# Will this change to a Trainium2 kernel pass its check?

The kernel runs 3 model parts in a row (eva02, sana, gemma270) on the 8 cores of one Trainium2 chip. It is written with Tile and Bass and kept as a source tree under src/, which a build step joins into one file. The check builds it, runs it in the instruction-level simulator with the race detector on, and compares the outputs with a reference. The source before the change passes.

## The change

~~~diff
--- a/src/eva02/own_norm.py
+++ b/src/eva02/own_norm.py
@@ -1,6 +1,6 @@
 import concourse.bass as bass
 from src.common.norm import RowNorm
-from src.common.ops import ADD, MULT
+from src.common.ops import ADD
 from src.common.warm import spin
 def loads(env, s, t, g):
     nc, c = env.nc, env.consts
@@ -12,12 +12,12 @@
     env.vec_n.load(s, nc.scalar, False)
     env.stream.pump(s, 1)
     x(nc.scalar, 2)
-    odd = nc.scalar.partition_id() % 2
+    odd = nc.gpsimd.partition_id() % 2
     for half in range(2):
         first = odd * 512 if half == 0 else 512 - odd * 512
         for i, n in enumerate(("cos", "sin")):
             src = g(n)[bass.ds(first, 512), :].rearrange("(t p) c -> p t c", p=128)
-            nc.scalar.dma_start(out=t["angles"][:, i, half * 4:half * 4 + 4], in_=src).then_inc(env.sem("angles"), 16)
+            nc.gpsimd.dma_start(out=t["angles"][:, i, half * 4:half * 4 + 4], in_=src).then_inc(env.sem("angles"), 16)
     x(nc.sync, 3)
     pid = nc.sync.partition_id()
     nc.sync.dma_start(out=t["x_own"][:], in_=g("x")[bass.ds(pid // 2 * 128, 128), :]).then_inc(env.sem("x_own"), 16)
@@ -50,20 +50,23 @@
     statistics(0)
     ready = c.cast(s)
     env.vec_n.transpose(s, c.ident, ready, 7)
-    weights(env, s, t)
+    biases(env, s, t)
     statistics(1)
+    gains(env, s, t, 0, 3)
     turn(0)
     statistics(2)
+    gains(env, s, t, 3, 5)
     turn(1)
     statistics(3)
+    gains(env, s, t, 5, 8)
     table(env, s, t, 0)
     turn(2)
     table(env, s, t, 1)
     turn(3)
     nc.scalar.preload_act_table_set("natural_log_exp_and_others")
-    spin(nc, s, ar, 6, c.ident, t["expand"][:, 0, 0:512], 8, [])
+    spin(nc, s, ar, 6, c.ident, t["expand"][:, 0, 0:512], 3, [])
     s.uses(t["x4"], t["xh"], t["x_own"], t["w_gain"], t["bias"], env.rows.tile, t["angles"], t["expand"], t["trig"], ar.pairs[3], ar.pairs[2])
-def weights(env, s, t):
+def biases(env, s, t):
     nc, ar, v, w = env.nc, env.arena, env.vec_n, env.stream.peek(0)
     s.dve.wait(s.dve, v.ready)
     b16 = s.dve.sig(nc.vector.tensor_copy(t["bias16"][:], v.cols[:, 8:16]))
@@ -75,11 +78,13 @@
     p = s.pe.sig(x)
     s.dve.wait(s.pe, p)
     s.dve.sig(nc.vector.tensor_tensor(out=t["bias"][:], in0=ar.bank(6)[:, 0:3], in1=v.cols[:, 16:19], op=ADD))
-    s.pool.wait_dma(*env.stream.landed(0))
-    s.pool.wait(s.dve, v.ready)
-    for i in (1, 0, 2):
-        s.pool.sig(nc.gpsimd.tensor_tensor(out=t["w_gain"][:, i], in0=w[:, i], in1=v.cols[:, 0:8].unsqueeze(2).to_broadcast([128, 8, 128]), op=MULT))
     s.uses(t["bias16"], env.stream.slot(0))
+def gains(env, s, t, k0, k1):
+    nc, v, w = env.nc, env.vec_n, env.stream.peek(0)
+    s.act.wait_dma(*env.stream.landed(0))
+    s.act.wait(s.dve, v.ready)
+    for k in range(k0, k1):
+        s.act.sig(nc.scalar.mul(t["w_gain"][:, :, k, :], w[:, :, k, :], v.cols[:, k:k + 1]))
 def expand(env, s, t):
     nc = env.nc
     s.pool.wait_dma(env.sem("angles"), 64)
~~~

## Review

The change moves the angles loads to the gpsimd queue, moves the w_gain products from gpsimd to the scalar engine in three parts, and cuts a spin count from 8 to 3. What does src/eva02/own_norm.py look like before the change, and which waits stand around these lines?

~~~text
$ cat -n src/eva02/own_norm.py | sed -n '1,80p'
1	import concourse.bass as bass
2	from src.common.norm import RowNorm
3	from src.common.ops import ADD, MULT
4	from src.common.warm import spin
5	def loads(env, s, t, g):
6	    nc, c = env.nc, env.consts
7	    x = lambda q, i: q.dma_start(out=t["x4"][:, i], in_=g("x")[i * 128:i * 128 + 128, :]).then_inc(env.sem(f"x{i}"), 16)
8	    nc.scalar.preload_act_table_set("abs_reciprocal_sqrt_and_small")
9	    x(nc.sync, 0)
10	    c.load(nc.scalar)
11	    x(nc.scalar, 1)
12	    env.vec_n.load(s, nc.scalar, False)
13	    env.stream.pump(s, 1)
14	    x(nc.scalar, 2)
15	    odd = nc.scalar.partition_id() % 2
16	    for half in range(2):
17	        first = odd * 512 if half == 0 else 512 - odd * 512
18	        for i, n in enumerate(("cos", "sin")):
19	            src = g(n)[bass.ds(first, 512), :].rearrange("(t p) c -> p t c", p=128)
20	            nc.scalar.dma_start(out=t["angles"][:, i, half * 4:half * 4 + 4], in_=src).then_inc(env.sem("angles"), 16)
21	    x(nc.sync, 3)
22	    pid = nc.sync.partition_id()
23	    nc.sync.dma_start(out=t["x_own"][:], in_=g("x")[bass.ds(pid // 2 * 128, 128), :]).then_inc(env.sem("x_own"), 16)
24	    env.vec_a.load(s, nc.sync, True)
25	    env.rows.load(nc.sync)
26	    env.vec_b.load(s, nc.sync, True)
27	def run(env, s, t, g):
28	    nc, ar, c = env.nc, env.arena, env.consts
29	    loads(env, s, t, g)
30	    c.start(s)
31	    norms, xh_read = {}, {}
32	    def statistics(i):
33	        norms[i] = RowNorm(env, s, ("e_a", "e_a2")[i % 2], 1e-6)
34	        s.dve.wait_dma(env.sem(f"x{i}"), 16)
35	        for h in range(2):
36	            norms[i].chunk(t["x4"][:, i, h * 512:h * 512 + 512])
37	        norms[i].finish()
38	    def turn(i):
39	        xh = t["xh"][:, i % 2]
40	        if i > 1:
41	            s.dve.wait(s.pe, xh_read[i - 2])
42	        s.pe.wait(*norms[i].apply(xh, t["x4"][:, i]))
43	        for k in range(8):
44	            v = nc.tensor.transpose(ar.bank16(i)[:, k * 128:k * 128 + 128], xh[:, k * 128:k * 128 + 128], c.ident)
45	        xh_read[i] = s.pe.sig(v)
46	        s.act.wait(s.pe, xh_read[i])
47	        a = s.act.sig(nc.scalar.copy(t[f"a{i}"][:].rearrange("p k c -> p (k c)"), ar.bank16(i)))
48	        s.hold(s.act, a, t[f"a{i}"], ar.pairs[i // 2])
49	    expand(env, s, t)
50	    statistics(0)
51	    ready = c.cast(s)
52	    env.vec_n.transpose(s, c.ident, ready, 7)
53	    weights(env, s, t)
54	    statistics(1)
55	    turn(0)
56	    statistics(2)
57	    turn(1)
58	    statistics(3)
59	    table(env, s, t, 0)
60	    turn(2)
61	    table(env, s, t, 1)
62	    turn(3)
63	    nc.scalar.preload_act_table_set("natural_log_exp_and_others")
64	    spin(nc, s, ar, 6, c.ident, t["expand"][:, 0, 0:512], 8, [])
65	    s.uses(t["x4"], t["xh"], t["x_own"], t["w_gain"], t["bias"], env.rows.tile, t["angles"], t["expand"], t["trig"], ar.pairs[3], ar.pairs[2])
66	def weights(env, s, t):
67	    nc, ar, v, w = env.nc, env.arena, env.vec_n, env.stream.peek(0)
68	    s.dve.wait(s.dve, v.ready)
69	    b16 = s.dve.sig(nc.vector.tensor_copy(t["bias16"][:], v.cols[:, 8:16]))
70	    s.pe.wait_dma(*env.stream.landed(0))
71	    s.pe.wait(s.dve, b16)
72	    for i in range(3):
73	        for k in range(8):
74	            x = nc.tensor.matmul(ar.bank(6)[:, i:i + 1], w[:, i, k, :], t["bias16"][:, k:k + 1], start=k == 0, stop=k == 7)
75	    p = s.pe.sig(x)
76	    s.dve.wait(s.pe, p)
77	    s.dve.sig(nc.vector.tensor_tensor(out=t["bias"][:], in0=ar.bank(6)[:, 0:3], in1=v.cols[:, 16:19], op=ADD))
78	    s.pool.wait_dma(*env.stream.landed(0))
79	    s.pool.wait(s.dve, v.ready)
80	    for i in (1, 0, 2):
~~~

Lines 78 to 80 show the pool engine waiting for the weights and for v.ready before the w_gain products, and line 65 lists w_gain among the uses. The listing shows w_gain used as a tile of the t dictionary without its allocation or reader. Where in src/ are w_gain, angles, trig and the expand tile allocated and read?

~~~text
$ grep -rnE 'w_gain|"angles"|"trig"|"expand"|"bias16"|own_norm' src
src/eva02/layer.py:1:from src.eva02 import attention, gate, hidden, mlp_in, own_norm
src/eva02/layer.py:6:        own_norm.run(env, s, t, g)
src/eva02/project.py:11:        self.w = t["w_gain"]
src/eva02/project.py:39:        a = s.pool.sig(nc.gpsimd.tensor_tensor(out=t["turn_a"][:, b], in0=raw, in1=t["trig"][:, 0, c5], op=MULT))
src/eva02/project.py:41:        m = s.dve.sig(nc.vector.tensor_tensor(out=t["turn_b"][:, b], in0=bank, in1=t["trig"][:, 1, c5], op=MULT))
src/eva02/plan.py:3:    "trig": ([128, 2, 1024], BF16, "work", 0),
src/eva02/plan.py:4:    "expand": ([128, 2, 1024], BF16, "work", 4096),
src/eva02/plan.py:5:    "angles": ([128, 2, 8, 32], BF16, "work", 8192),
src/eva02/plan.py:9:    "w_gain": ([128, 3, 8, 128], BF16, "work", 23552),
src/eva02/plan.py:17:    "bias16": ([128, 8], BF16, "work", 44064),
src/eva02/attention.py:64:    names = ("a0", "a1", "a2", "a3", "b0", "b1", "b2", "b3", "w_gain", "bias", "raw", "trig", "turn_a", "turn_b", "qk", "val", "probs", "m_row", "max_part", "max_neg", "max_t", "recip", "mix")
src/eva02/own_norm.py:20:            nc.scalar.dma_start(out=t["angles"][:, i, half * 4:half * 4 + 4], in_=src).then_inc(env.sem("angles"), 16)
src/eva02/own_norm.py:64:    spin(nc, s, ar, 6, c.ident, t["expand"][:, 0, 0:512], 8, [])
src/eva02/own_norm.py:65:    s.uses(t["x4"], t["xh"], t["x_own"], t["w_gain"], t["bias"], env.rows.tile, t["angles"], t["expand"], t["trig"], ar.pairs[3], ar.pairs[2])
src/eva02/own_norm.py:69:    b16 = s.dve.sig(nc.vector.tensor_copy(t["bias16"][:], v.cols[:, 8:16]))
src/eva02/own_norm.py:74:            x = nc.tensor.matmul(ar.bank(6)[:, i:i + 1], w[:, i, k, :], t["bias16"][:, k:k + 1], start=k == 0, stop=k == 7)
src/eva02/own_norm.py:81:        s.pool.sig(nc.gpsimd.tensor_tensor(out=t["w_gain"][:, i], in0=w[:, i], in1=v.cols[:, 0:8].unsqueeze(2).to_broadcast([128, 8, 128]), op=MULT))
src/eva02/own_norm.py:82:    s.uses(t["bias16"], env.stream.slot(0))
src/eva02/own_norm.py:85:    s.pool.wait_dma(env.sem("angles"), 64)
src/eva02/own_norm.py:86:    ex = t["expand"][:].rearrange("p i (t h j two) -> p i t h j two", t=8, h=2, j=32)
src/eva02/own_norm.py:89:            env.expanded = s.pool.sig(nc.gpsimd.tensor_copy(ex[:, i, :, h], t["angles"][:, i].unsqueeze(3).to_broadcast([128, 8, 32, 2])))
src/eva02/own_norm.py:94:        v = nc.tensor.transpose(ar.bank16(4 + i)[:, k * 128:k * 128 + 128], t["expand"][:, i, k * 128:k * 128 + 128], c.ident)
src/eva02/own_norm.py:96:    s.act.sig(nc.scalar.copy(t["trig"][:, i], ar.bank16(4 + i)))
~~~

The grep shows that src/eva02/project.py line 11 takes w_gain as its weights, and attention.py line 64 names it too. Does project.py make a wait, one on the pool or one on act, before its matmuls read w_gain?

~~~text
$ cat -n src/eva02/project.py | sed -n '1,80p'
1	from src.common.ops import ADD, FN, MULT
2	Q, K, V = 0, 1, 2
3	BANK = {(K, 0): 0, (K, 1): 1, (Q, 0): 2, (V, 0): 3, (Q, 1): 4, (V, 1): 5}
4	TURN = {(K, 0): 6, (K, 1): 7, (Q, 0): 6, (Q, 1): 7}
5	class Projections:
6	    def __init__(self, env, s, t):
7	        self.env, self.s, self.t = env, s, t
8	        self.nc, self.ar, self.c = env.nc, env.arena, env.consts
9	        self.raw, self.turned, self.free, self.read = {}, {}, {}, {}
10	        self.load, _ = env.stream.take(s)
11	        self.w = t["w_gain"]
12	    def matmuls(self, u, ks):
13	        i, ch = u
14	        for k in ks:
15	            for j in range(4):
16	                out = self.ar.bank(BANK[u])[:, j * 128:j * 128 + 128]
17	                v = self.nc.tensor.matmul(out, self.w[:, i, k, :], self.t[f"{'ab'[ch]}{j}"][:, k, :], start=k == 0 and j == 0, stop=k == 7 and j == 3)
18	        return v
19	    def finish(self, u, ks=range(8)):
20	        nc, s, (i, ch) = self.nc, self.s, u
21	        n = s.pe.sig(self.matmuls(u, ks))
22	        s.act.wait(s.pe, n)
23	        out = self.t["raw"][:, i, ch * 512:ch * 512 + 512]
24	        self.raw[u] = s.act.sig(nc.scalar.activation(out=out, in_=self.ar.bank(BANK[u]), func=FN.Identity, bias=self.t["bias"][:, i:i + 1], scale=1.0))
25	        self.read[u] = (s.act, self.raw[u])
26	        self.last = n
27	    def turn(self, u, on_pool=False):
28	        nc, s, t, (i, ch) = self.nc, self.s, self.t, u
29	        c5 = slice(ch * 512, ch * 512 + 512)
30	        bank, raw, b = self.ar.bank(TURN[u]), t["raw"][:, i, c5], len(self.turned) % 2
31	        s.pe.wait(s.act, self.raw[u])
32	        for w in self.free.get(TURN[u], []):
33	            s.pe.wait(*w)
34	        p = s.pe.sig(nc.tensor.matmul(bank, self.c.rot, raw, start=True, stop=True))
35	        s.pool.wait(s.act, self.raw[u])
36	        for w in self.free.get(("turn", b), []):
37	            s.pool.wait(*w)
38	            s.dve.wait(*w)
39	        a = s.pool.sig(nc.gpsimd.tensor_tensor(out=t["turn_a"][:, b], in0=raw, in1=t["trig"][:, 0, c5], op=MULT))
40	        s.dve.wait(s.pe, p)
41	        m = s.dve.sig(nc.vector.tensor_tensor(out=t["turn_b"][:, b], in0=bank, in1=t["trig"][:, 1, c5], op=MULT))
42	        self.free[TURN[u]] = [(s.dve, m)]
43	        lane, eng = (s.pool, nc.gpsimd) if on_pool else (s.dve, nc.vector)
44	        lane.wait(s.pool, a)
45	        lane.wait(s.dve, m)
46	        self.turned[u] = (lane, lane.sig(eng.tensor_tensor(out=t["qk"][:, i, c5], in0=t["turn_a"][:, b], in1=t["turn_b"][:, b], op=ADD)))
47	        self.free["turn", b] = [self.turned[u]]
48	    def values(self, ch, bank, free):
49	        nc, s, t = self.nc, self.s, self.t
50	        s.pe.wait(s.act, self.raw[V, ch])
51	        for w in free:
52	            s.pe.wait(*w)
53	        for j in range(4):
54	            col = ch * 512 + j * 128
55	            v = nc.tensor.transpose(self.ar.bank16(bank)[:, j * 128:j * 128 + 128], t["raw"][:, V, col:col + 128], self.c.ident)
56	        p = s.pe.sig(v)
57	        s.act.wait(s.pe, p)
58	        out = t["val"][:, ch * 4:ch * 4 + 4].rearrange("p a b -> p (a b)")
59	        self.read["val", ch] = (s.act, s.act.sig(nc.scalar.copy(out, self.ar.bank16(bank)[:, 0:512])))
~~~

The lines of own_norm use stream.pump, peek, landed and slot, whose definitions were not in those lines. Where are they defined, and who else calls them?

~~~text
$ grep -rnE 'def (pump|peek|landed|slot|uses|hold|sig|wait|wait_dma|spin|take|next|free)\b|stream\.' src
src/sana/layer.py:10:    env.stream.lift("states", s, s.pe, s.pe.n)
src/sana/layer.py:21:    env.stream.settle()
src/sana/layer.py:26:    env.stream.settle()
src/sana/layer.py:46:    env.stream.settle()
src/sana/layer.py:50:            env.stream.give(s, n, done[2])
src/sana/layer.py:62:    env.stream.settle()
src/sana/mlp.py:8:    loads = [env.stream.take(s) for _ in range(3)]
src/sana/mlp.py:16:        env.stream.give(s, n, p)
src/sana/mlp.py:38:            loads.append(env.stream.take(s))
src/sana/mlp.py:46:            env.stream.give(s, loads[k // 2][0], n)
src/sana/mlp.py:63:            loads.append(env.stream.take(s))
src/sana/enter.py:35:            load, w = env.stream.take(s)
src/sana/enter.py:42:            env.stream.give(s, load, done[-1] if u == 2 else s.pe.sig(v))
src/sana/attend.py:6:    loads = [env.stream.take(s) for _ in range(3)]
src/sana/attend.py:25:        env.stream.give(s, n, p)
src/common/rowbias.py:12:    def wait(self, s):
src/common/warm.py:1:def spin(nc, s, arena, bank, lhsT, rhs, n, ready):
src/common/stream.py:20:    def slot(self, n):
src/common/stream.py:32:    def pump(self, s, upto=None, after=None):
src/common/stream.py:50:    def peek(self, n):
src/common/stream.py:52:    def landed(self, n):
src/common/stream.py:54:    def take(self, s):
src/common/lanes.py:5:    def sig(self, inst):
src/common/lanes.py:9:    def wait(self, other, n):
src/common/lanes.py:13:    def wait_dma(self, sem, n):
src/common/lanes.py:21:    def hold(self, lane, n, *tensors):
src/common/lanes.py:26:    def uses(self, *tensors):
src/gemma270/layer.py:17:    env.stream.settle()
src/gemma270/mlp.py:20:    load, w = env.stream.take(s)
src/gemma270/mlp.py:28:    env.stream.give(s, load, done[1])
src/gemma270/mlp.py:37:    load, w = env.stream.take(s)
src/gemma270/mlp.py:43:    env.stream.give(s, load, p)
src/gemma270/project.py:17:    (a, wa), (b, wb), (c, wkv) = (env.stream.take(s) for _ in range(3))
src/gemma270/project.py:28:        env.stream.give(s, n, p_v)
src/gemma270/leave.py:6:    (a, wa), (b, wb) = env.stream.take(s), env.stream.take(s)
src/gemma270/leave.py:13:    env.stream.give(s, a, p)
src/gemma270/leave.py:14:    env.stream.give(s, b, p)
src/gemma270/cache.py:11:    load, w = env.stream.take(s)
src/gemma270/cache.py:25:    env.stream.give(s, load, p)
src/eva02/layer.py:12:    env.stream.settle()
(58 lines in all)
~~~

Lines 12 to 18 of project.py start the matmuls on w_gain with no wait, so the ordering must come from elsewhere. What do wait, sig, hold and uses in lanes.py do, and how does the boundary of a section order the engines?

~~~text
$ cat -n src/common/lanes.py | sed -n '1,80p'
1	from contextlib import contextmanager
2	class Lane:
3	    def __init__(self, eng, sem):
4	        self.eng, self.sem, self.n, self.seen = eng, sem, 0, {}
5	    def sig(self, inst):
6	        inst.then_inc(self.sem, 1)
7	        self.n += 1
8	        return self.n
9	    def wait(self, other, n):
10	        if n > self.seen.get(id(other), 0):
11	            self.seen[id(other)] = n
12	            self.eng.wait_ge(other.sem, n)
13	    def wait_dma(self, sem, n):
14	        self.eng.wait_ge(sem, n)
15	class Section:
16	    def __init__(self, nc, sems):
17	        self.pe, self.act, self.dve, self.pool = (
18	            Lane(e, s) for e, s in zip((nc.tensor, nc.scalar, nc.vector, nc.gpsimd), sems)
19	        )
20	        self.done, self.all, self.late, self.norm_read = {}, [], [], {}
21	    def hold(self, lane, n, *tensors):
22	        self.done.setdefault((lane.sem, n), []).extend(t[:] for t in tensors)
23	    def hold_all(self, waits, *tensors):
24	        for w in waits:
25	            self.hold(*w, *tensors)
26	    def uses(self, *tensors):
27	        self.all.extend(tensors)
28	    def close(self):
29	        for tensor, given in self.late:
30	            if not given():
31	                self.hold(self.pe, self.pe.n, tensor)
32	        lanes = [x for x in (self.pe, self.act, self.dve, self.pool) if x.n]
33	        for x in lanes:
34	            self.hold(x, x.n, *self.all)
35	        return self.done
36	class Lanes:
37	    def __init__(self, tc):
38	        self.tc = tc
39	        self.sets = [[tc.alloc_semaphore(f"{e}{i}") for e in ("pe", "act", "dve", "pool")] for i in range(2)]
40	        self.turn = 0
41	    @contextmanager
42	    def section(self, name):
43	        s = Section(self.tc.nc, self.sets[self.turn])
44	        self.turn ^= 1
45	        done = {}
46	        with self.tc.tile_critical(name=name, done=done):
47	            yield s
48	            done.update(s.close())
~~~

The grep shows stream.py with slot, pump, peek, landed and take at lines 20 to 54. How is slot reuse ordered, on which queue do the weight loads run, and does any wait depend on the pool lane?

~~~text
$ cat -n src/common/stream.py | sed -n '1,80p'
1	from src.common.arena import BF16, SLOTS, SLOT
2	class Load:
3	    def __init__(self, shape, parts):
4	        self.shape, self.parts = shape, parts
5	class Stream:
6	    def __init__(self, tc, arena):
7	        self.nc, self.arena = tc.nc, arena
8	        self.filled = [tc.alloc_semaphore(f"filled{i}") for i in range(SLOTS)]
9	        self.level = [0] * SLOTS
10	        self.slots = [arena.place(f"slot{i}", [128, SLOT // 2], BF16, "ring", i * SLOT) for i in range(SLOTS)]
11	        self.fences = {}
12	        self.loads, self.issued, self.taken, self.credit, self.target = [], 0, 0, {}, {}
13	    def add(self, loads):
14	        self.loads += loads
15	    def fence(self, name):
16	        self.fences[name] = len(self.loads)
17	    def lift(self, name, s, lane, count):
18	        del self.fences[name]
19	        self.pump(s, after=(lane, count))
20	    def slot(self, n):
21	        return self.slots[n % SLOTS]
22	    def view(self, n):
23	        shape = self.loads[n].shape
24	        size = 1
25	        for d in shape:
26	            size *= d
27	        flat = self.slot(n)[:, 0:size]
28	        if len(shape) == 1:
29	            return flat
30	        names = " ".join("abc"[:len(shape)])
31	        return flat.rearrange(f"p ({names}) -> p {names}", **dict(zip("abc", shape)))
32	    def pump(self, s, upto=None, after=None):
33	        if after:
34	            self.nc.sync.wait_ge(after[0].sem, after[1])
35	        while self.issued < min([upto or len(self.loads), len(self.loads), *self.fences.values()]):
36	            n = self.issued
37	            if n >= SLOTS:
38	                if n - SLOTS not in self.credit:
39	                    return
40	                lane, count = self.credit[n - SLOTS]
41	                if lane is not None:
42	                    self.nc.sync.wait_ge(lane.sem, count)
43	            view = self.view(n)
44	            for pick, src in self.loads[n].parts:
45	                self.nc.sync.dma_start(out=pick(view), in_=src).then_inc(self.filled[n % SLOTS], 16)
46	                self.level[n % SLOTS] += 16
47	            self.target[n] = self.level[n % SLOTS]
48	            s.hold(s.pe, max(s.pe.n, 1), self.slot(n))
49	            self.issued += 1
50	    def peek(self, n):
51	        return self.view(n)
52	    def landed(self, n):
53	        return self.filled[n % SLOTS], self.target[n]
54	    def take(self, s):
55	        n = self.taken
56	        self.taken += 1
57	        s.pe.wait_dma(self.filled[n % SLOTS], self.target[n])
58	        s.late.append((self.slot(n), lambda: n in self.credit))
59	        return n, self.view(n)
60	    def give(self, s, n, count):
61	        self.credit[n] = (s.pe, count)
62	        s.hold(s.pe, count, self.slot(n))
63	        self.pump(s)
64	    def settle(self):
65	        self.credit = {n: (None, 0) for n in self.credit}
66	def by_rows(src, k0, k1, pick=lambda v: v, cols=None, step=1):
67	    src = src[:, :] if cols is None else src[:, cols]
68	    out = []
69	    for k in range(k0, k1, step):
70	        n = min(step, k1 - k)
71	        part = src[k * 128:(k + n) * 128, :].rearrange("(k p) c -> p k c", k=n)
72	        out.append((lambda v, a=k - k0, b=k - k0 + n: pick(v)[:, a:b], part))
73	    return out
~~~

The own_norm listing uses env.vec_n with load, transpose, cols and ready from a file not shown yet. What do the vector loads, their cols tile and ready hold?

~~~text
$ grep -rnE 'vec_n|vec_a|\.cols|\.ready|class Vec|def transpose' src
src/sana/layer.py:16:    s.uses(env.consts.half, env.vec_b.cols, env.rows.tile)
src/sana/layer.py:44:        s.uses(t["h2T_s"], t["h2T_s_par"], env.vec_b.cols)
src/sana/enter.py:79:    s.uses(*(t[n] for n in ("xh_s", "kk", "vv", "bd", "part_in", "x2")), env.vec_b.cols, env.consts.half)
src/common/norm.py:23:        self.ready = s.act.sig(nc.scalar.activation(out=m["rs"][:], in_=m["mv"][:, 1:2], func=FN.Abs_reciprocal_sqrt, bias=self.eps, scale=1.0))
src/common/norm.py:26:        s.dve.wait(s.act, self.ready)
src/common/norm.py:27:        s.norm_read[self.site] = (s.act, self.ready)
src/common/vectors.py:2:class Vectors:
src/common/vectors.py:10:        self.cols = arena.place(name + "_cols", [128, 128], F32, "consts", at)
src/common/vectors.py:24:    def transpose(self, s, ident, ready, bank):
src/common/vectors.py:30:        s.uses(self.rows, self.cols)
src/common/vectors.py:31:        self.ready = s.dve.sig(self.nc.vector.tensor_copy(self.cols[:, 0:self.n], ps))
src/common/vectors.py:32:        return self.ready
src/common/vectors.py:34:        return self.cols[:, self.col[key] + k:self.col[key] + k + 1]
src/common/env.py:13:        self.vec_n = Vectors(tc, arena, "vec_n", 3392, [("e_" + n, e(n)) for n in ("g_a", "b_a", "b_q", "b_k", "b_v")])
src/common/env.py:14:        self.vec_a = Vectors(tc, arena, "vec_a", 1856, [("e_" + n, e(n)) for n in ("g_m", "b_m", "g_hid", "b_hid")]
src/gemma270/hand.py:12:    nc, v, c = env.nc, env.vec_a, env.consts
src/gemma270/hand.py:13:    one = v.cols[:, v.col["g_g_a"]:v.col["g_g_a"] + 20]
src/gemma270/hand.py:20:        lo_hi = v.cols[:, at:at + 2].unsqueeze(1).to_broadcast([128, n_h, 2])
src/gemma270/hand.py:22:        mul(t["turn_c"][:, 1, heads, 0:1], v.cols[:, at + 1:at + 2].unsqueeze(1).to_broadcast([128, n_h, 1]), v("g_sin"), -1.0)
src/gemma270/hand.py:23:        mul(t["turn_c"][:, 1, heads, 1:2], v.cols[:, at:at + 1].unsqueeze(1).to_broadcast([128, n_h, 1]), v("g_sin"))
src/gemma270/hand.py:28:    s.uses(v.cols, t["turn_c"], t["mask"], t["k_new"])
src/gemma270/layer.py:15:        s.uses(*(t[x] for x in names.split()), env.vec_a.cols, env.consts.half, env.consts.small, *pairs)
src/gemma270/layer.py:23:        s.uses(*(t[x] for x in "x2_all sq r_m h_n h2_g ge hid_g part".split()), env.vec_a.cols, env.consts.half, env.consts.small, *pairs[1:3])
src/gemma270/layer.py:27:        s.uses(*(t[x] for x in "parts y_sum sq r_m h_n x2_all out_T out_g".split()), env.vec_a.cols, env.consts.half, env.consts.small, pairs[3])
src/gemma270/mlp.py:5:    nc, v, x = env.nc, env.vec_a, t["x2_all"]
src/gemma270/mlp.py:10:    g = v.cols[:, v.col["g_g_m"]:v.col["g_g_m"] + 5]
src/gemma270/mlp.py:47:    nc, ar, v, y = env.nc, env.arena, env.vec_a, t["y_sum"]
src/gemma270/mlp.py:58:    g = v.cols[:, v.col["g_g_m2"]:v.col["g_g_m2"] + 5].unsqueeze(2)
src/gemma270/project.py:8:    nc, x, v = env.nc, tokens(t), env.vec_a
src/gemma270/project.py:12:    g = v.cols[:, v.col["g_g_a"]:v.col["g_g_a"] + 5].unsqueeze(2)
src/gemma270/leave.py:17:    nc, ar, v = env.nc, env.arena, env.vec_a
src/gemma270/leave.py:23:    g = v.cols[:, v.col["g_g_a2"]:v.col["g_g_a2"] + 5].unsqueeze(2)
src/eva02/scores.py:24:        self.ready = s.dve.sig(nc.vector.tensor_scalar(out=t["max_neg"][:, :, i4].rearrange("p h i -> p i h"), in0=t["max_t"][:], scalar1=-1.0, scalar2=None, op0=MULT))
src/eva02/scores.py:29:        s.pe.wait(s.dve, self.ready)
src/eva02/hidden.py:18:    nc, v, hid, h = env.nc, env.vec_a, t["hid"][:, tile], []
src/eva02/hidden.py:63:    s.uses(env.consts.half, env.vec_a.cols)
src/eva02/own_norm.py:12:    env.vec_n.load(s, nc.scalar, False)
src/eva02/own_norm.py:24:    env.vec_a.load(s, nc.sync, True)
src/eva02/own_norm.py:52:    env.vec_n.transpose(s, c.ident, ready, 7)
src/eva02/own_norm.py:67:    nc, ar, v, w = env.nc, env.arena, env.vec_n, env.stream.peek(0)
(50 lines in all)
~~~

The change moves the angles loads onto gpsimd; the lines so far show pool work in project.py and, at own_norm lines 85 and 89, the angles wait and the copies. Which lines of src/ use gpsimd, the pool lane, partition_id or the angles semaphore?

~~~text
$ grep -rnE 'gpsimd|s\.pool|partition_id|sem\("angles|def sem\b' src
src/sana/enter.py:59:    s.pe.wait(s.pool, s.pool.n)
src/sana/enter.py:71:    s.pool.wait(s.pe, last[1])
src/sana/enter.py:72:    s.pool.sig(nc.gpsimd.memset(t["vv"][:, :, 32:33], 1.0))
src/sana/enter.py:73:    s.pool.sig(nc.gpsimd.memset(t["bd"][:], 0.0))
src/common/outputs.py:12:            nc.gpsimd.dma_start(out=self.out[0:128, :], in_=self.tile[:, 0:self.width])
src/common/outputs.py:13:            nc.gpsimd.dma_start(out=self.out[128:1024, :], in_=self.rows[128:1024, :])
src/common/lanes.py:18:            Lane(e, s) for e, s in zip((nc.tensor, nc.scalar, nc.vector, nc.gpsimd), sems)
src/common/env.py:22:    def sem(self, name):
src/gemma270/hand.py:14:    n = s.pool.sig(nc.gpsimd.tensor_scalar(out=one, in0=one, scalar1=1.0, scalar2=None, op0=ADD))
src/gemma270/hand.py:15:    mul = lambda out, a, b, k=1.0: s.pool.sig(nc.gpsimd.tensor_scalar(out=out, in0=a, scalar1=b, scalar2=k, op0=MULT, op1=MULT))
src/gemma270/hand.py:16:    s.pool.wait(s.pool, n)
src/gemma270/hand.py:26:        s.pool.sig(nc.gpsimd.tensor_scalar(out=t["mask"][:, 4 * b:4 * b + 4], in0=col, scalar1=30000.0, scalar2=-30000.0, op0=MULT, op1=ADD))
src/gemma270/hand.py:27:    n = s.pool.sig(nc.gpsimd.memset(t["k_new"][:], 0.0))
src/eva02/mixing.py:8:        self.odd = env.nc.vector.partition_id() % 2
src/eva02/project.py:35:        s.pool.wait(s.act, self.raw[u])
src/eva02/project.py:37:            s.pool.wait(*w)
src/eva02/project.py:39:        a = s.pool.sig(nc.gpsimd.tensor_tensor(out=t["turn_a"][:, b], in0=raw, in1=t["trig"][:, 0, c5], op=MULT))
src/eva02/project.py:43:        lane, eng = (s.pool, nc.gpsimd) if on_pool else (s.dve, nc.vector)
src/eva02/project.py:44:        lane.wait(s.pool, a)
src/eva02/own_norm.py:15:    odd = nc.scalar.partition_id() % 2
src/eva02/own_norm.py:20:            nc.scalar.dma_start(out=t["angles"][:, i, half * 4:half * 4 + 4], in_=src).then_inc(env.sem("angles"), 16)
src/eva02/own_norm.py:22:    pid = nc.sync.partition_id()
src/eva02/own_norm.py:78:    s.pool.wait_dma(*env.stream.landed(0))
src/eva02/own_norm.py:79:    s.pool.wait(s.dve, v.ready)
src/eva02/own_norm.py:81:        s.pool.sig(nc.gpsimd.tensor_tensor(out=t["w_gain"][:, i], in0=w[:, i], in1=v.cols[:, 0:8].unsqueeze(2).to_broadcast([128, 8, 128]), op=MULT))
src/eva02/own_norm.py:85:    s.pool.wait_dma(env.sem("angles"), 64)
src/eva02/own_norm.py:89:            env.expanded = s.pool.sig(nc.gpsimd.tensor_copy(ex[:, i, :, h], t["angles"][:, i].unsqueeze(3).to_broadcast([128, 8, 32, 2])))
src/eva02/own_norm.py:92:    s.pe.wait(s.pool, env.expanded)
~~~

Vectors ends cols on DVE with v.ready, and own_norm.py calls expand at line 49, before weights at line 53. What do the docs say on DMAs started from gpsimd and on the done mapping of tile_critical?

~~~text
$ grep -rnE '[Gg]p[Ss]imd.*(DMA|dma|drain|port)|(DMA|dma).*([Gg]p[Ss]imd|SWDGE)|SWDGE|done=' docs
(library or docs, not printed)
~~~

The docs grep pointed to lines 169 to 200 of docs/trainium-docs/engines/05-dma-engines.md, where Pool keeps a count of the semaphores that its software DMAs signal. What does that page ask of the angles semaphore and its release?

~~~text
$ cat -n docs/trainium-docs/engines/05-dma-engines.md | sed -n '167,204p'
(library or docs, not printed)
~~~

The lines show that attention's matmuls read w_gain with no wait of their own, so it is left to the section's close, which holds the listed tiles at the last count of each lane that has signalled, to order act's products. What do the docs say about a done mapping's tensors, and about mixed engine and DMA writers of a semaphore inside tile_critical?

~~~text
$ grep -rnE tile_critical docs
(library or docs, not printed)
~~~

By the DMA page, a semaphore that the kernel itself puts on a gpsimd DMA starts its count from 0, and until it is released the permitted changes are those of software-DGE DMAs sharing one queue_num and of inc_swdge_sem calls for that same queue; the angles semaphore appears in src/ at own_norm lines 20 and 85 alone. The docs grep pointed to lines 118 to 140 of docs/trainium-docs/programming-models/02-tile.md: what does done demand there?

~~~text
$ cat -n docs/trainium-docs/programming-models/02-tile.md | sed -n '116,160p'
(library or docs, not printed)
~~~

The Tile page says, for a section with done=, that code after it whose order hangs on how the body used a listed tile is held until that tile's semaphore value, and that a tile with more than one key counts as finished once every one of them is reached. The open points are the ACT function that mul lowers to and the bodies of arena.place, scores.py and mixing.py. Do these make the run fail?

## Verdict

1. The change moves four angles DMAs from scalar to gpsimd, moves the w_gain products from pool to act in column groups 0-2, 3-4 and 5-7, and cuts the final spin to 3.
2. Angles: own_norm.py line 85 still waits for 64 (4 x 16) on pool before lines 86-89 read. loads precedes expand, so Pool issues the DMAs before that wait. The grep shows the semaphore at lines 20 and 85, so the DMA page's stray-increment rule is met.
3. Product inputs: pool waited at lines 78-79 for load 0 and v.ready; gains puts both waits on act. Scale is column k, as in the old broadcast; the eight columns are covered once, and cols is F32.
4. Readers of w_gain: project.py lines 12-18 have no wait. Line 65 lists w_gain, slot(0) is listed at line 82, vectors.py line 30 lists cols, and lanes.py lines 32-34 hold each at act's final count. By the done= rules of 02-tile.md, code after the section whose order hangs on how the body used a listed tile is held until that tile's value (line 153), and a tile with more than one key until every one of them is reached (line 147). This weighs most and closes, also for the slot 0 refill.
5. Deadlock: act waits for a sync-queue load and a DVE copy, neither needing the later act work. turn's act counts are taken in program order. env.expanded precedes the removed pool work.
6. Open: the ACT function behind mul, and arena.place, scores.py and mixing.py, unread; likely harmless.

Forecast: passes.

## The check

~~~text
tile_stack_eva02_sana_gemma270.py: 42 modules, 1732 lines
Relative error of output 0 in the simulator: 4.780e-03
Relative error of output 1 in the simulator: 4.270e-03
Relative error of output 2 in the simulator: 5.753e-03
1 passed
~~~

## What the pass rests on

The run passed with relative errors of 4.780e-03, 4.270e-03 and 5.753e-03. A removed wait on angles could show as a race or as an unwritten read. Where in lib/concourse are the race detector's and the uninitialized-read checks made?

~~~text
$ grep -rnE 'RaceCondition|uninitialized|potentially conflicting' lib/concourse
(library or docs, not printed)
~~~

The earlier grep put the angles wait at line 85 of the old file, and the changed file has shifted lines. Where does the wait stand now, and does anything else stand between the angles loads and the copies?

~~~text
$ cat -n src/eva02/own_norm.py | sed -n '45,101p'
45	        xh_read[i] = s.pe.sig(v)
46	        s.act.wait(s.pe, xh_read[i])
47	        a = s.act.sig(nc.scalar.copy(t[f"a{i}"][:].rearrange("p k c -> p (k c)"), ar.bank16(i)))
48	        s.hold(s.act, a, t[f"a{i}"], ar.pairs[i // 2])
49	    expand(env, s, t)
50	    statistics(0)
51	    ready = c.cast(s)
52	    env.vec_n.transpose(s, c.ident, ready, 7)
53	    biases(env, s, t)
54	    statistics(1)
55	    gains(env, s, t, 0, 3)
56	    turn(0)
57	    statistics(2)
58	    gains(env, s, t, 3, 5)
59	    turn(1)
60	    statistics(3)
61	    gains(env, s, t, 5, 8)
62	    table(env, s, t, 0)
63	    turn(2)
64	    table(env, s, t, 1)
65	    turn(3)
66	    nc.scalar.preload_act_table_set("natural_log_exp_and_others")
67	    spin(nc, s, ar, 6, c.ident, t["expand"][:, 0, 0:512], 3, [])
68	    s.uses(t["x4"], t["xh"], t["x_own"], t["w_gain"], t["bias"], env.rows.tile, t["angles"], t["expand"], t["trig"], ar.pairs[3], ar.pairs[2])
69	def biases(env, s, t):
70	    nc, ar, v, w = env.nc, env.arena, env.vec_n, env.stream.peek(0)
71	    s.dve.wait(s.dve, v.ready)
72	    b16 = s.dve.sig(nc.vector.tensor_copy(t["bias16"][:], v.cols[:, 8:16]))
73	    s.pe.wait_dma(*env.stream.landed(0))
74	    s.pe.wait(s.dve, b16)
75	    for i in range(3):
76	        for k in range(8):
77	            x = nc.tensor.matmul(ar.bank(6)[:, i:i + 1], w[:, i, k, :], t["bias16"][:, k:k + 1], start=k == 0, stop=k == 7)
78	    p = s.pe.sig(x)
79	    s.dve.wait(s.pe, p)
80	    s.dve.sig(nc.vector.tensor_tensor(out=t["bias"][:], in0=ar.bank(6)[:, 0:3], in1=v.cols[:, 16:19], op=ADD))
81	    s.uses(t["bias16"], env.stream.slot(0))
82	def gains(env, s, t, k0, k1):
83	    nc, v, w = env.nc, env.vec_n, env.stream.peek(0)
84	    s.act.wait_dma(*env.stream.landed(0))
85	    s.act.wait(s.dve, v.ready)
86	    for k in range(k0, k1):
87	        s.act.sig(nc.scalar.mul(t["w_gain"][:, :, k, :], w[:, :, k, :], v.cols[:, k:k + 1]))
88	def expand(env, s, t):
89	    nc = env.nc
90	    s.pool.wait_dma(env.sem("angles"), 64)
91	    ex = t["expand"][:].rearrange("p i (t h j two) -> p i t h j two", t=8, h=2, j=32)
92	    for i in range(2):
93	        for h in range(2):
94	            env.expanded = s.pool.sig(nc.gpsimd.tensor_copy(ex[:, i, :, h], t["angles"][:, i].unsqueeze(3).to_broadcast([128, 8, 32, 2])))
95	def table(env, s, t, i):
96	    nc, ar, c = env.nc, env.arena, env.consts
97	    s.pe.wait(s.pool, env.expanded)
98	    for k in range(8):
99	        v = nc.tensor.transpose(ar.bank16(4 + i)[:, k * 128:k * 128 + 128], t["expand"][:, i, k * 128:k * 128 + 128], c.ident)
100	    s.act.wait(s.pe, s.pe.sig(v))
101	    s.act.sig(nc.scalar.copy(t["trig"][:, i], ar.bank16(4 + i)))
~~~

The wait stands on the pool lane at line 90 of own_norm.py, ahead of the copies at line 94. The library grep pointed to race_detector.pyi lines 41 to 141. When does the detector judge a DMA write against a read?

~~~text
$ cat -n lib/concourse/race_detector.pyi | sed -n '90,168p'
(library or docs, not printed)
~~~

The simulator's check of what a read finds is separate from the race detector. Which lines of bass_interp_rust.pyi describe check_uninitialized_reads and when a read is judged?

~~~text
$ grep -rnE 'uninit|unwritten|never.written|detect_race|race_detect' lib/concourse/bass_interp_rust.pyi
(library or docs, not printed)
~~~

The stub shows that, with check_uninitialized_reads at its default of True, a read of unwritten bytes, or of bytes last written through another tensor, raises. In the changed own_norm.py, line 90 is the wait that stands between the moved angles loads and the copies at line 94. Does the run fail without it, and under which name?

The change moves the angles loads from the scalar queue to gpsimd, the engine that copies angles into expand at line 94. Standing on the same engine orders the start of those DMAs, not their landing. The wait for 64 at line 90 (four DMAs of 16 each) alone stands between them in the body of the section, and Tile adds no wait between a body's instructions that would replace it. Without it, the copies should start while the DMAs are still writing angles, and the race detector should likely report the read.

~~~diff
--- a/src/eva02/own_norm.py
+++ b/src/eva02/own_norm.py
@@ -87,7 +87,6 @@
         s.act.sig(nc.scalar.mul(t["w_gain"][:, :, k, :], w[:, :, k, :], v.cols[:, k:k + 1]))
 def expand(env, s, t):
     nc = env.nc
-    s.pool.wait_dma(env.sem("angles"), 64)
     ex = t["expand"][:].rearrange("p i (t h j two) -> p i t h j two", t=8, h=2, j=32)
     for i in range(2):
         for h in range(2):
~~~

The kernel should build, and the run should likely fail with a data race (RaceCondition) between the gpsimd copy that reads angles and a gpsimd DMA that writes it; an unwritten read of angles is the less likely alternative.

~~~text
tile_stack_eva02_sana_gemma270.py: 42 modules, 1731 lines
E   concourse.bass_interp.WorkerRaceCondition: Worker process crashed during simulation: 1 (exit code 1), 2 (exit code 1), 3 (exit code 1), 4 (exit code 1), 5 (exit code 1), 6 (exit code 1), 7 (exit code 1), 8 (exit code 1)
E   Worker 1 raised bass_rust.RaceCondition: Single-core race (core 0)
E   READ(timed_kernel/angles_141) without proper synchronization with prior op WRITE(timed_kernel/angles_141) that updates angles to 16, but this READ only waited on angles >= 0. The prior op is SDMA packets on SWDGE queue 0 (qPoolDynamic) engines 0,1,2,3,4,5,6,7,8,9,10,11,12,13,14,15 (#0 on engine 0).
E   Prior Instruction I-260 :  PL DMACopy out=[dt.bfloat16@timed_kernel/angles_141_set:[[512, 128], [32, 4], [1, 32]], R64[Pool_bcreg0_lo:Pool_bcreg0_hi]] in=[dt.bfloat16@eva02_cos_set:R[Pool_tmp_18746][[32, 128], [4096, 4], [1, 32]], R64[Pool_bcreg0_lo:Pool_bcreg0_hi]] queue=qPoolDynamic mode=Copy oob_is_err=True cce_op=AluOpType.bypass single_packet=False ant_dge_precooked=False  update:S[angles]+=16 layer=timed_kernel
E   Current Instruction I-304 :  PL TensorCopy out=[dt.bfloat16@timed_kernel/expand_140_set:[[2048, 128], [128, 8], [1, 64]]] in=[dt.bfloat16@timed_kernel/angles_141_set:[[512, 128], [1, 256], [0, 2]]]  update:S[pool0]++1 layer=timed_kernel
E   Prior WRITE AP: PhysicalAccessPattern(ap=[[512, 128], [32, 4], [1, 32]], offset=0, dtype=dt.bfloat16, dynamic_ap_info=None, memref='timed_kernel/angles_141', memsetref='timed_kernel/angles_141_set', shape_register=None, bass_ap=None)
E   Current READ AP: PhysicalAccessPattern(ap=[[512, 128], [1, 256], [0, 2]], offset=0, dtype=dt.bfloat16, dynamic_ap_info=None, memref='timed_kernel/angles_141', memsetref='timed_kernel/angles_141_set', shape_register=None, bass_ap=None)
E   Shadow view of prior WRITE:11
E   Shadow view of current READ:21
E   Prior Instruction Traceback:
E     File "test_sim_stack_eva02_sana_gemma270.py", line 1161, in test_tile_stack_eva02_sana_gemma270
E       _rtest()
E     File "test_sim_stack_eva02_sana_gemma270.py", line 867, in test_tile_stack_eva02_sana_gemma270
E       _ret = tile_stack_eva02_sana_gemma270_kernel(tc, ins, outs)
E     File "src/main.py:17, in tile_stack_eva02_sana_gemma270_kernel
E       schedule__run(common_env__Env(tc, common_arena__Arena(tc.nc, ctx), ins), outs)
E     File "src/schedule.py:34, in schedule__run
E       sana_layer__enter_section(env, t, ex, eva02_layer__run(env, t, ex))
E     File "src/eva02/layer.py:6, in eva02_layer__run
E       eva02_own_norm__run(env, s, t, g)
E     File "src/eva02/own_norm.py:29, in eva02_own_norm__run
E       eva02_own_norm__loads(env, s, t, g)
E     File "src/eva02/own_norm.py:20, in eva02_own_norm__loads
E       nc.gpsimd.dma_start(out=t["angles"][:, i, half * 4:half * 4 + 4], in_=src).then_inc(env.sem("angles"), 16)
E   Current Instruction Traceback:
E     File "test_sim_stack_eva02_sana_gemma270.py", line 1161, in test_tile_stack_eva02_sana_gemma270
E       _rtest()
E     File "test_sim_stack_eva02_sana_gemma270.py", line 867, in test_tile_stack_eva02_sana_gemma270
E       _ret = tile_stack_eva02_sana_gemma270_kernel(tc, ins, outs)
E     File "src/main.py:17, in tile_stack_eva02_sana_gemma270_kernel
E       schedule__run(common_env__Env(tc, common_arena__Arena(tc.nc, ctx), ins), outs)
E     File "src/schedule.py:34, in schedule__run
E       sana_layer__enter_section(env, t, ex, eva02_layer__run(env, t, ex))
E     File "src/eva02/layer.py:6, in eva02_layer__run
E       eva02_own_norm__run(env, s, t, g)
E     File "src/eva02/own_norm.py:49, in eva02_own_norm__run
E       eva02_own_norm__expand(env, s, t)
E     File "src/eva02/own_norm.py:93, in eva02_own_norm__expand
E       env.expanded = s.pool.sig(nc.gpsimd.tensor_copy(ex[:, i, :, h], t["angles"][:, i].unsqueeze(3).to_broadcast([128, 8, 32, 2])))
E   caused by RuntimeError: in instruction I-304: OpDebugInfo(OpDebugInfoData { op_name: None, tensorizer_id: None, filename: Some("tile_stack_eva02_sana_gemma270.py"), lineno: Some(941), bass_funcname: Some("eva02_own_norm__expand"), kernel_name: Some("test_tile_stack_eva02_sana_gemma270:timed_kernel"), 
E   (The other workers' errors are in this exception's `raised`, and on stderr.)
1 failed
~~~

## Why

In src/eva02/own_norm.py the change starts the four angles DMAs on gpsimd, and expand keeps its pool wait for 64 on the angles semaphore, four increments of 16, ahead of the copies into expand. The run without that wait bears this out: worker 1 raised RaceCondition between the first cos DMA on SWDGE queue 0 and a gpsimd TensorCopy that waited on angles >= 0. For w_gain, gains waits on act for load 0 and v.ready, and run lists w_gain in s.uses, which Section.close in src/common/lanes.py holds at act's last count. No run isolates that half. In these runs the copies held behind the wait for all 64, with the angles DMAs on scalar or on gpsimd, and raced when the wait was removed with DMAs and copies both on gpsimd.

Read before the verdict: src/eva02/own_norm.py:1-80, src/eva02/project.py:1-80, src/common/lanes.py:1-80, src/common/stream.py:1-80, docs/trainium-docs/engines/05-dma-engines.md:167-204, docs/trainium-docs/programming-models/02-tile.md:116-160.
